# Will this change to a Trainium2 kernel pass its check?

The kernel runs 3 model parts in a row (bertl, mixerl, mpt1b) on the 8 cores of one Trainium2 chip. It is written with Tile and Bass and kept as a source tree under src/, which a build step joins into one file. The check builds it, runs it in the instruction-level simulator with the race detector on, and compares the outputs with a reference. The source before the change passes.

## The change

~~~diff
--- a/src/bertl/outproj.py
+++ b/src/bertl/outproj.py
@@ -3,6 +3,7 @@
 from src.common import norms
 from src.common.ctx import ALU
 from src.common.flip import flip_rows
+from src.common.layout import CHUNKS, Q
 from src.common.section import Section
 def _project(k, g, between):
     nc, a, s = k.nc, k.a, k.s
@@ -36,7 +37,7 @@
 def flip(k, g):
     a, s = k.a, k.s
     rows, pair = GROUPS[g][1], ROWS[g][3]
-    outs = [(slice(32 * c, 32 * c + 32), a[f"x1TA{c}"]) for c in range(3)] if g == "A" else [(slice(0, rows), a["x1TB"])]
+    outs = [(slice(Q * i, Q * j), a[f"x1TA{c}"]) for c, (i, j) in enumerate(CHUNKS)] if g == "A" else [(slice(0, rows), a["x1TB"])]
     marks = flip_rows(k, a["nrm" + g][:], rows, pair, [(part, out[:]) for part, out in outs])
     for (_, out), pieces in zip(outs, marks):
         for m in pieces:
--- a/src/bertl/plan.py
+++ b/src/bertl/plan.py
@@ -1,4 +1,5 @@
 from src.common.ctx import BF, F32
+from src.common.layout import CHUNKS
 PLAN = {
     "part": (4384, (128, 10, 2, 2), F32, 0, 1),
     "bv": (4544, (128, 128), BF, 0, 0),
@@ -40,10 +41,10 @@
 }
 for _i, _n in enumerate(("bo", "ga", "ba", "gm", "bm", "bd")):
     PLAN["r_" + _n] = (67584 + 2048 * _i, (96, 1024), BF, 0, 4 if _n in ("gm", "bm") else 2)
-for _i in range(3):
-    PLAN[f"x1TA{_i}"] = (206336 + 512 * _i, (128, 8, 32), BF, 1, 1)
-    PLAN[f"allxA{_i}"] = (88576 + 4096 * _i, (128, 8, 8, 32), BF, 0, 2)
-    PLAN[f"hidA{_i}"] = (203264 + 2048 * _i, (128, 4, 2, 128), BF, 2, 2)
+for _i, (_a, _b) in enumerate(CHUNKS):
+    PLAN[f"x1TA{_i}"] = (206336 + 256 * _a, (128, 8, 16 * (_b - _a)), BF, 1, 1)
+    PLAN[f"allxA{_i}"] = (88576 + 2048 * _a, (128, 8, 8, 16 * (_b - _a)), BF, 0, 2)
+    PLAN[f"hidA{_i}"] = (203264 + 1024 * _a, (128, 4, _b - _a, 128), BF, 2, 2)
 for _i in range(4):
     PLAN[f"p{_i}"] = (109056 + 2048 * _i, (128, 2, 512), BF, 1, 1)
 PLAN["ls"] = (117248, (128, 512), F32, 1, 1)
--- a/src/common/layout.py
+++ b/src/common/layout.py
@@ -2,6 +2,9 @@
 Q = 16
 ALL = ("core_a", "core_b", "hbm")
 GROUPS = [list(range(CORES))]
+CHUNKS = ((0, 1), (1, 2), (2, 4), (4, 6))
+def chunk(j):
+    return next((c, j - first) for c, (first, last) in enumerate(CHUNKS) if j < last)
 SHARDS = {
     "bertl_w_q": (None, ALL), "bertl_w_k": (None, ALL), "bertl_w_v": (None, ALL),
     "bertl_b_q": (ALL,), "bertl_b_k": (ALL,), "bertl_b_v": (ALL,),
--- a/src/common/mlp.py
+++ b/src/common/mlp.py
@@ -3,21 +3,32 @@
 def _pair(k):
     k.unit = (k.unit + 1) % 2
     return k.unit
-def up(k, w, x, hid, m, cols, col, wm=None):
+def _sum(k, bank, w, xs, wm, first, n):
+    kt = xs[0].shape[2]
+    for f in range(first, first + n):
+        rhs = xs[f // kt][:, :, f % kt, :]
+        mm = k.nc.tensor.matmul(bank, lhsT=w[:, f, wm * 128 : (wm + 1) * 128], rhs=rhs, start=f == 0, stop=f == kt * len(xs) - 1)
+    return mm
+def begin(k, w, xs, wm):
+    a, x, i = k.a, xs[0], _pair(k)
+    with Section(k, "up_begin") as s:
+        m = s.pe.mark(_sum(k, a.pairs[i][:, 0, : 8 * x.shape[3]], w, xs, wm, 0, x.shape[2]))
+        s.ends(m, w, x, a.pairs[i])
+    return i
+def up(k, w, x, hid, m, cols, col, wm=None, begun=None):
     nc, a = k.nc, k.a
-    i = _pair(k)
+    xs = x if isinstance(x, list) else [x]
+    i = _pair(k) if begun is None else begun
     wm = m if wm is None else wm
-    kt, n = x.shape[2], 8 * x.shape[3]
+    kt, n = xs[0].shape[2], 8 * xs[0].shape[3]
     with Section(k, "up") as s:
-        bank = a.pairs[i][:, 0, :n]
-        for f in range(kt):
-            mm = nc.tensor.matmul(bank, lhsT=w[:, f, wm * 128 : (wm + 1) * 128], rhs=x[:, :, f, :], start=f == 0, stop=f == kt - 1)
-        full = s.pe.mark(mm)
+        bank, first = a.pairs[i][:, 0, :n], 0 if begun is None else kt
+        full = s.pe.mark(_sum(k, bank, w, xs, wm, first, kt * len(xs) - first))
         s.act.wait(full)
         out = hid[:, m].rearrange("p j (r q) -> p r j q", q=16)
         b = cols[:, col + m : col + m + 1] if cols is not None else 0.0
         e = s.act.mark(nc.scalar.activation(out=out, in_=bank.rearrange("p (r j q) -> p r j q", r=8, q=16), func=ACT.Gelu_apprx_tanh, bias=b))
-        s.ends(full, w, x)
+        s.ends(full, w, *xs[begun is not None :])
         s.ends(e, a.pairs[i], hid, *([cols] if cols is not None else []))
 def down(k, w, hid, j, part):
     nc, a = k.nc, k.a
--- a/src/common/stream.py
+++ b/src/common/stream.py
@@ -49,10 +49,6 @@
     def open(self):
         self.gates += 1
         self.k.nc.tensor.nop().then_inc(self.gate_sem, 1)
-    def turn(self):
-        with self._section({}):
-            self.open()
-            self.k.nc.sync.wait_ge(self.gate_sem, self.gates)
     def later(self, src, columns, order=None):
         pieces = [iter(self._pieces(tensor, src, c0)) for tensor, c0 in columns]
         self.waiting += [next(pieces[i]) for i in order] if order else [x for p in pieces for x in p]
--- a/src/mixerl/channelnorm.py
+++ b/src/mixerl/channelnorm.py
@@ -1,6 +1,7 @@
 from src.common import norms
 from src.common.ctx import ALU
 from src.common.flip import flip_rows
+from src.common.layout import CHUNKS, Q
 from src.common.section import Section
 from src.mixerl.config import EPS
 def norm(k):
@@ -25,10 +26,10 @@
         s.ends(m, ln, a["n1"], a["x1m"])
 def flip(k):
     a = k.a
-    parts = [(slice(32 * i, 32 * i + 32), a[f"n1T{i}"][:]) for i in range(3)]
+    parts = [(slice(Q * first, Q * last), a[f"n1T{i}"][:]) for i, (first, last) in enumerate(CHUNKS)]
     with Section(k, "flip_c") as s:
         marks = flip_rows(k, a["n1"][:], 96, 3, parts)
-        for i in range(3):
+        for i in range(len(CHUNKS)):
             for m in marks[i]:
                 s.makes(m, a[f"n1T{i}"])
                 s.ends(m, a.pairs[3])
--- a/src/mixerl/plan.py
+++ b/src/mixerl/plan.py
@@ -1,4 +1,5 @@
 from src.common.ctx import BF, F32
+from src.common.layout import CHUNKS
 PLAN = {
     "wtu": (6144, (128, 6, 512), BF, 0, 3),
     "wtd": (12288, (128, 4, 768), BF, 0, 3),
@@ -16,10 +17,10 @@
     "n1": (196096, (96, 1024), BF, 3, 3),
     "y1": (204800, (96, 1024), BF, 4, 5),
 }
-for _i in range(3):
-    PLAN[f"n1T{_i}"] = (206848 + 512 * _i, (128, 8, 32), BF, 3, 4)
-    PLAN[f"alln{_i}"] = (88576 + 4096 * _i, (128, 8, 8, 32), BF, 3, 4)
-    PLAN[f"mhid{_i}"] = (109056 + 2048 * _i, (128, 4, 2, 128), BF, 4, 4)
+for _i, (_a, _b) in enumerate(CHUNKS):
+    PLAN[f"n1T{_i}"] = (206848 + 256 * _a, (128, 8, 16 * (_b - _a)), BF, 3, 4)
+    PLAN[f"alln{_i}"] = (88576 + 2048 * _a, (128, 8, 8, 16 * (_b - _a)), BF, 3, 4)
+    PLAN[f"mhid{_i}"] = (109056 + 1024 * _a, (128, 4, _b - _a, 128), BF, 4, 4)
 for _j, _at in enumerate((67584, 69632, 71680, 77824, 133632, 135680)):
     PLAN[f"mpart{_j}"] = (115200 + 2048 * _j, (128, 1024), BF, 4, 4)
     PLAN[f"mrp{_j}"] = (_at, (128, 1024), BF, 4, 4)
--- a/src/mpt1b/norm.py
+++ b/src/mpt1b/norm.py
@@ -18,11 +18,11 @@
                 mm = nc.tensor.matmul(bank[:, n * 64 : (n + 1) * 64], lhsT=a["pn"][:64, f : f + 128], rhs=a["ident"][:64, :64], start=True, stop=True)
             full = s.pe.mark(mm)
             src = bank.rearrange("p (f t two) -> p f t two", f=4, two=2)[:, :, :, 1]
-            dst = a["pnT"][:, 4 * half : 4 * half + 4, :]
+            dst = a[f"pnT{half}"][:]
             line = s.dve if half else s.act
             line.wait(full)
             e = line.mark(nc.vector.tensor_copy(out=dst, in_=src) if half else nc.scalar.copy(out=dst, in_=src))
-            s.makes(e, a["pnT"])
+            s.makes(e, a[f"pnT{half}"])
             s.ends(e, a.pairs[2])
         s.ends(full, a["pn"], a["ident"])
 
--- a/src/mpt1b/plan.py
+++ b/src/mpt1b/plan.py
@@ -1,16 +1,16 @@
 from src.common.ctx import BF, F32
 PLAN = {
     "odd": (6144, (128, 2, 128), BF, 4, 5),
-    "palln": (127488, (128, 8, 8, 32), BF, 4, 5),
     "fold0": (137728, (128, 512), F32, 4, 4),
     "fold1": (139776, (128, 512), F32, 4, 4),
     "phid": (96768, (128, 8, 2, 128), BF, 5, 5),
     "pn": (117248, (96, 1024), BF, 5, 5),
-    "pnT": (119296, (128, 8, 32), BF, 5, 5),
 }
 for _i, _at in enumerate((187904, 196096, 51200, 59392)):
     PLAN[f"pwd{_i}"] = (_at, (128, 8, 512), BF, 4, 5)
 for _i in range(2):
+    PLAN[f"palln{_i}"] = (127488 + 2048 * _i, (128, 8, 4, 32), BF, 4, 5)
+    PLAN[f"pnT{_i}"] = (119296 + 256 * _i, (128, 4, 32), BF, 5, 5)
     PLAN[f"pwu{_i}"] = (150016 + 16384 * _i, (128, 16, 512), BF, 2, 5)
 for _i in range(8):
     PLAN[f"prp{_i}"] = (100864 + 1024 * _i, (128, 512), BF, 5, 5)
--- a/src/schedule.py
+++ b/src/schedule.py
@@ -4,7 +4,7 @@
 from src.bertl import outproj, residual, secondnorm
 from src.bertl import plan as bertl_plan
 from src.bertl.attention import group_a, group_b
-from src.common import consts, gain, mlp, plan, rows, stream
+from src.common import consts, gain, layout, mlp, plan, rows, stream
 from src.common.arena import Arena, plan_of
 from src.common.ctx import Ctx
 from src.common.exchange import Link
@@ -58,7 +58,7 @@
     output.store(k, k.outs[i][rows, :], k.every[i][rows, :])
 def first_link(k):
     a = k.a
-    with Link(k, "attention", 5, [a[n][:] for n in ("recvA", "recvB", "allxA0", "allxA1", "allxA2")]) as link:
+    with Link(k, "attention", 6, [a[n][:] for n in ("recvA", "recvB", *(f"allxA{c}" for c in range(4)))]) as link:
         group_a(k)
         k.pid = k.nc.sync.partition_id()
         k.pid_both = k.nc.partition_id([EngineType.SP, EngineType.Activation])
@@ -66,7 +66,7 @@
         warm(k, 3, 3)
         outproj.project_a(k)
         group_b(k, lambda k: outproj.flip(k, "A"))
-        for c in range(3):
+        for c in range(4):
             link.gather(a[f"allxA{c}"][:], a[f"x1TA{c}"][:], "R p k t -> S p R k t")
         link.scatter(a["recvB"][:], a["mixB"][:], "R p S t -> S p R t")
         k.nc.scalar.preload_act_table_set("gelu_apprx_tanh_and_others")
@@ -78,23 +78,27 @@
     outs = [a[n][:] for n in ("allxB", *(f"rp{j}" for j in range(6)), "ht", "ot")]
     with Link(k, "tokens", 8, [*outs, k.every[0][0:768, :]]) as link:
         mpt1b_loads.up(k)
-        for m in range(4):
-            up(k, "wu", "allxA0", "hidA0", m, "bertl", drips=2 * (m == 3))
+        def units(c, ms, drips=0):
+            for m in ms:
+                up(k, "wu", f"allxA{c}", f"hidA{c}", m, "bertl", drips)
+        units(0, range(4))
+        units(1, range(4))
+        units(2, (0, 1), 3)
         outproj.project_b(k)
         k.stream.drip(4, opened=True)
-        for m in range(4):
-            up(k, "wu", "allxA1", "hidA1", m, "bertl", drips=1)
-        outproj.flip_b(k)
-        link.gather(a["allxB"][:], a["x1TB"][:], "R p k t -> S p R k t")
-        consts.columns(k, "vecs1", "cols1", 6)
-        consts.selectors(k)
-        residual.keep(k, "B")
+        units(2, (2, 3), 1)
         early = link.group(4)
         for j in range(6):
-            for m in {2: (0, 1), 3: (2, 3)}.get(j, ()):
-                up(k, "wu", "allxA2", "hidA2", m, "bertl")
-            down(k, "wd", f"hidA{j // 2}", j % 2, f"part{j}")
+            units(3, {2: (0, 1), 3: (2, 3)}.get(j, ()))
+            c, at = layout.chunk(j)
+            down(k, "wd", f"hidA{c}", at, f"part{j}")
             send_part(k, link, f"rp{j}", f"part{j}", early if j < 4 else None)
+            if j == 0:
+                outproj.flip_b(k)
+                link.gather(a["allxB"][:], a["x1TB"][:], "R p k t -> S p R k t")
+                consts.columns(k, "vecs1", "cols1", 6)
+                consts.selectors(k)
+                residual.keep(k, "B")
         for m in range(2):
             up(k, "wu", "allxB", "hidB", m, "bertl")
         secondnorm.add_kept(k, "A")
@@ -119,17 +123,15 @@
         link.scatter(a["ot"][:], a["o2"][:], "R (S q) j c -> S (j q) (R c)", hold=True, S=8, q=16)
 def third_link(k):
     a = k.a
-    outs = ("alln0", "alln1", "alln2", *(f"mrp{j}" for j in range(6)), *(f"rp{j}" for j in range(6, 10)), "palln")
-    with Link(k, "channels", 10, [*(a[n][:] for n in outs), k.every[0][768:1280, :], k.every[1][0:512, :]]) as link:
+    outs = (*(f"alln{c}" for c in range(4)), *(f"mrp{j}" for j in range(6)), *(f"rp{j}" for j in range(6, 10)), "palln0", "palln1")
+    with Link(k, "channels", 12, [*(a[n][:] for n in outs), k.every[0][768:1280, :], k.every[1][0:512, :]]) as link:
         down(k, "wd", "hidB", 2, "part8")
         channelnorm.norm(k)
-        k.stream.turn()
-        store_tiles(k, 0, 0, 3)
-        store_tiles(k, 0, 3, 6)
+        k.stream.drip(2)
         down(k, "wd", "hidB", 3, "part9")
         warm(k, 4, 0)
         channelnorm.flip(k)
-        for c in range(3):
+        for c in range(4):
             link.gather(a[f"alln{c}"][:], a[f"n1T{c}"][:], "R p k t -> S p R k t")
         channelnorm.keep(k)
         warm(k, 14, 0)
@@ -142,25 +144,32 @@
             if isinstance(name, tuple):
                 up(k, "cwu", f"alln{name[0]}", f"mhid{name[0]}", name[1], "mixerl", drips)
             else:
-                down(k, "cwd", f"mhid{name // 2}", name % 2, f"mpart{name}", drips)
+                c, at = layout.chunk(name)
+                down(k, "cwd", f"mhid{c}", at, f"mpart{name}", drips)
                 if name < 4:
                     send_part(k, link, f"mrp{name}", f"mpart{name}", early if name < 3 else None)
             for _ in range(n_folds):
                 fold.fold(k, next(folds))
         for c in range(2):
             for m in range(4):
-                unit((c, m), 1, drips=c)
-        unit((2, 0), 1, drips=1)
+                unit((c, m), 1)
+        for m in range(4):
+            unit((2, m), 1, drips=1 - m % 2)
+            if m % 2:
+                store_tiles(k, 0, m - 1, m + 1)
+        unit((3, 0), 1)
+        store_tiles(k, 0, 4, 6)
         for j in range(4):
-            unit(j, 1, drips=j < 3)
+            unit(j, j < 3, drips=j < 3)
         for m in range(1, 4):
-            unit((2, m), 1, drips=1)
+            unit((3, m), 0, drips=1)
         unit(4, 0, drips=1)
         finish.finish(k, 0, lambda made: norm.norm(k, made))
         unit(5, 0)
         secondnorm.add_kept(k, "B")
         norm.flip(k)
-        link.gather(a["palln"][:], a["pnT"][:], "R p k t -> S p R k t")
+        for h in range(2):
+            link.gather(a[f"palln{h}"][:], a[f"pnT{h}"][:], "R p k t -> S p R k t")
         last = link.group(2)
         for j in (4, 5):
             send_part(k, link, f"mrp{j}", f"mpart{j}", last)
@@ -175,8 +184,10 @@
     assert len(k.stream.waiting) <= 4
     copies = ((i, j, j + 1) for i, j in (*((1, j) for j in range(4)), *((0, j) for j in range(6, 10)), (1, 4), (1, 5)))
     with Link(k, "mpt", 15, [a[f"prp{i}"][:] for i in range(8)] + [k.every[1][512:768, :]] + [a[f"all_y2{p}{g}"][:] for p in "acb" for g in range(2)]) as link:
+        halves = [a[f"palln{h}"] for h in range(2)]
+        started = [mlp.begin(k, a["pwu0"], halves, m) for m in range(2)]
         for m in range(8):
-            mlp.up(k, a[f"pwu{m // 4}"], a["palln"], a["phid"], m, None, 0, wm=m % 4)
+            mlp.up(k, a[f"pwu{m // 4}"], halves, a["phid"], m, None, 0, wm=m % 4, begun=started[m] if m < 2 else None)
             k.stream.drip(m < 4)
             store_tiles(k, *next(copies))
             if m == 3:
~~~

## Review

The change splits group A gathers into four chunks, splits palln and pnT, removes Stream.turn and moves drips, stores and link groups. Which files make up src/, so that placement, stream and link code can be opened?

~~~text
$ wc -l src/*
    1 src/NAME
   78 src/bertl/attention.py
    8 src/bertl/config.py
   68 src/bertl/inproj.py
   30 src/bertl/loads.py
   61 src/bertl/outproj.py
   58 src/bertl/plan.py
   65 src/bertl/probs.py
   29 src/bertl/residual.py
   47 src/bertl/scores.py
   41 src/bertl/secondnorm.py
  206 src/build.py
   37 src/common/arena.py
   49 src/common/consts.py
   17 src/common/ctx.py
   35 src/common/exchange.py
   21 src/common/flip.py
   22 src/common/gain.py
   11 src/common/layout.py
   35 src/common/mlp.py
   23 src/common/norms.py
   10 src/common/order.py
    9 src/common/output.py
   19 src/common/plan.py
   29 src/common/rows.py
   59 src/common/section.py
   62 src/common/stream.py
    9 src/common/warm.py
    6 src/main.py
   40 src/mixerl/channelnorm.py
    6 src/mixerl/config.py
   29 src/mixerl/finish.py
    6 src/mixerl/loads.py
   25 src/mixerl/plan.py
   33 src/mixerl/tokenmix.py
   12 src/mixerl/tokennorm.py
    4 src/mpt1b/config.py
   34 src/mpt1b/finish.py
   13 src/mpt1b/fold.py
    4 src/mpt1b/loads.py
   27 src/mpt1b/norm.py
   23 src/mpt1b/plan.py
  204 src/schedule.py
 1605 total
~~~

The listing gave schedule.py 204 lines. What order do the second link and the third link hold before the change, in lines 80 to 159?

~~~text
$ cat -n src/schedule.py | sed -n '80,159p'
80	        mpt1b_loads.up(k)
81	        for m in range(4):
82	            up(k, "wu", "allxA0", "hidA0", m, "bertl", drips=2 * (m == 3))
83	        outproj.project_b(k)
84	        k.stream.drip(4, opened=True)
85	        for m in range(4):
86	            up(k, "wu", "allxA1", "hidA1", m, "bertl", drips=1)
87	        outproj.flip_b(k)
88	        link.gather(a["allxB"][:], a["x1TB"][:], "R p k t -> S p R k t")
89	        consts.columns(k, "vecs1", "cols1", 6)
90	        consts.selectors(k)
91	        residual.keep(k, "B")
92	        early = link.group(4)
93	        for j in range(6):
94	            for m in {2: (0, 1), 3: (2, 3)}.get(j, ()):
95	                up(k, "wu", "allxA2", "hidA2", m, "bertl")
96	            down(k, "wd", f"hidA{j // 2}", j % 2, f"part{j}")
97	            send_part(k, link, f"rp{j}", f"part{j}", early if j < 4 else None)
98	        for m in range(2):
99	            up(k, "wu", "allxB", "hidB", m, "bertl")
100	        secondnorm.add_kept(k, "A")
101	        for tiles in ([0, 1, 2, 3], [4], [5]):
102	            secondnorm.add_up(k, "A", tiles)
103	        secondnorm.second_norm(k, "A")
104	        rows_out(k, link, 0, 0, 3, a["y0A"][0:48])
105	        tokennorm.norm(k)
106	        link.scatter(a["ht"][:], a["h"][:], "R (j q) (S c) -> S (R q) j c", hold=True, S=8, q=16)
107	        rows_out(k, link, 0, 3, 6, a["y0A"][48:96])
108	        for m in range(2, 4):
109	            up(k, "wu", "allxB", "hidB", m, "bertl", drips=2)
110	        warm(k, 4, 0)
111	        for j in (6, 7):
112	            down(k, "wd", "hidB", j - 6, f"part{j}")
113	        mpt1b_loads.down(k)
114	        gain.fold(k, "cwu", "cols1", mixerl.COL["g_c0"], mixerl.COL["b_c0"], mixerl.COL["b_c0up"], 0)
115	        k.stream.drip(2)
116	        warm(k, 5, 0)
117	        tokenmix.up(k)
118	        tokenmix.down(k)
119	        link.scatter(a["ot"][:], a["o2"][:], "R (S q) j c -> S (j q) (R c)", hold=True, S=8, q=16)
120	def third_link(k):
121	    a = k.a
122	    outs = ("alln0", "alln1", "alln2", *(f"mrp{j}" for j in range(6)), *(f"rp{j}" for j in range(6, 10)), "palln")
123	    with Link(k, "channels", 10, [*(a[n][:] for n in outs), k.every[0][768:1280, :], k.every[1][0:512, :]]) as link:
124	        down(k, "wd", "hidB", 2, "part8")
125	        channelnorm.norm(k)
126	        k.stream.turn()
127	        store_tiles(k, 0, 0, 3)
128	        store_tiles(k, 0, 3, 6)
129	        down(k, "wd", "hidB", 3, "part9")
130	        warm(k, 4, 0)
131	        channelnorm.flip(k)
132	        for c in range(3):
133	            link.gather(a[f"alln{c}"][:], a[f"n1T{c}"][:], "R p k t -> S p R k t")
134	        channelnorm.keep(k)
135	        warm(k, 14, 0)
136	        behind = link.group(4)
137	        for j in range(6, 10):
138	            send_part(k, link, f"rp{j}", f"part{j}", behind)
139	        early = link.group(3)
140	        folds = iter(range(16))
141	        def unit(name, n_folds, drips=0):
142	            if isinstance(name, tuple):
143	                up(k, "cwu", f"alln{name[0]}", f"mhid{name[0]}", name[1], "mixerl", drips)
144	            else:
145	                down(k, "cwd", f"mhid{name // 2}", name % 2, f"mpart{name}", drips)
146	                if name < 4:
147	                    send_part(k, link, f"mrp{name}", f"mpart{name}", early if name < 3 else None)
148	            for _ in range(n_folds):
149	                fold.fold(k, next(folds))
150	        for c in range(2):
151	            for m in range(4):
152	                unit((c, m), 1, drips=c)
153	        unit((2, 0), 1, drips=1)
154	        for j in range(4):
155	            unit(j, 1, drips=j < 3)
156	        for m in range(1, 4):
157	            unit((2, m), 1, drips=1)
158	        unit(4, 0, drips=1)
159	        finish.finish(k, 0, lambda made: norm.norm(k, made))
~~~

The listing gave stream.py 62 lines, and the change deletes its turn method. How do gates, drips, later and opened count and wait there?

~~~text
$ cat -n src/common/stream.py | sed -n '1,62p'
1	HEAD, DRIP = 12, 4
2	class Stream:
3	    def __init__(self, k):
4	        self.k, self.n, self.waiting = k, 0, []
5	        self.rings = {n: [k.tc.alloc_semaphore(f"load{n}_{i}") for i in range(n)] for n in (HEAD, DRIP)}
6	        self.turns = dict.fromkeys(self.rings, 0)
7	        self.soft = k.tc.alloc_semaphore("load_soft")
8	        self.gate_sem, self.gates = k.tc.alloc_semaphore("gate"), 0
9	    def _next(self, ring, n=1):
10	        at = self.turns[ring]
11	        self.turns[ring] += n
12	        return [(at + i) % ring for i in range(n)]
13	    def _section(self, done):
14	        self.n += 1
15	        return self.k.tc.tile_critical(name=f"load{self.n}", done=done)
16	    def load(self, tensor, parts, queue=None):
17	        sem = self.soft if queue is self.k.nc.gpsimd else self.rings[HEAD][self._next(HEAD)[0]]
18	        with self._section({(sem, 16 * len(parts)): [tensor[:]]}):
19	            for out, src in parts:
20	                (queue or self.k.nc.sync).dma_start(out=out, in_=src).then_inc(sem, 16)
21	    def indirect(self, tensors, start):
22	        with self._section({(self.soft, 16): [t[:] for t in tensors]}):
23	            start().then_inc(self.soft, 16)
24	    def rows(self, pairs):
25	        sem = self.rings[HEAD][self._next(HEAD)[0]]
26	        with self._section({(sem, 16 * len(pairs)): [t[:] for t, _ in pairs]}):
27	            for tensor, src in pairs:
28	                self.k.nc.sync.dma_start(out=tensor[0:1, :], in_=src[:].unsqueeze(0)).then_inc(sem, 16)
29	    def _pieces(self, tensor, src, c0=0):
30	        kt, m = tensor.shape[1], tensor.shape[2]
31	        rows = src[:, c0 : c0 + m].rearrange("(k p) m -> p k m", p=128)
32	        step = max(1, 1024 // m)
33	        return [(tensor, tensor[:, i : i + step, :], rows[:, i : i + step, :]) for i in range(0, kt, step)]
34	    def _load(self, pieces, ring, gate=0):
35	        k, sems, counts, done = self.k, self.rings[ring], [0] * ring, {}
36	        with self._section(done):
37	            if gate:
38	                if gate > self.gates:
39	                    self.open()
40	                k.nc.sync.wait_ge(self.gate_sem, gate)
41	            for r, (tensor, out, src) in zip(self._next(ring, len(pieces)), pieces):
42	                if counts[r]:
43	                    k.nc.sync.wait_ge(sems[r], counts[r])
44	                k.nc.sync.dma_start(out=out, in_=src).then_inc(sems[r], 16)
45	                counts[r] += 16
46	                done.setdefault((sems[r], counts[r]), []).append(tensor[:])
47	    def weight(self, tensor, src):
48	        self._load(self._pieces(tensor, src), HEAD)
49	    def open(self):
50	        self.gates += 1
51	        self.k.nc.tensor.nop().then_inc(self.gate_sem, 1)
52	    def turn(self):
53	        with self._section({}):
54	            self.open()
55	            self.k.nc.sync.wait_ge(self.gate_sem, self.gates)
56	    def later(self, src, columns, order=None):
57	        pieces = [iter(self._pieces(tensor, src, c0)) for tensor, c0 in columns]
58	        self.waiting += [next(pieces[i]) for i in order] if order else [x for p in pieces for x in p]
59	    def drip(self, n=1, opened=False):
60	        if n and self.waiting:
61	            self._load(self.waiting[:n], DRIP, self.gates + (not opened))
62	            del self.waiting[:n]
~~~

The listing gave exchange.py 35 lines, and the change raises two Link sizes. How does a Link count gathers, scatters and groups against its size argument?

~~~text
$ cat -n src/common/exchange.py | sed -n '1,35p'
1	from src.common import layout
2	class Link:
3	    def __init__(self, k, name, sends, outs):
4	        self.k, self.name, self.n = k, name, 0
5	        self.guard = k.tc.collective(replica_groups=layout.GROUPS, shared_outs=outs, sems=sends)
6	    def __enter__(self):
7	        self.cc = self.guard.__enter__()
8	        self.k.link = self
9	        return self
10	    def __exit__(self, *exc):
11	        assert exc[0] or self.n == len(self.cc.sems), (self.name, self.n)
12	        return self.guard.__exit__(*exc)
13	    def group(self, n):
14	        self.n += 1
15	        return Group(self.cc.sems[self.n - 1], n)
16	    def _send(self, out, in_, hold, group, **word):
17	        group = group or self.group(1)
18	        inc = self.cc.remote_dma_broadcast_einops(out, in_, remote_sem=group.sem, **word)
19	        if group.add(inc, [out]) and hold is not None:
20	            self.cc.wait_inc(group.sem, group.total, acquire=group.outs, block_collective=hold)
21	        return group
22	    def landed(self, group):
23	        self.cc.wait_inc(group.sem, group.total, acquire=group.outs, block_collective=True)
24	    def scatter(self, out, in_, pattern, hold=False, group=None, **sizes):
25	        return self._send(out, in_, hold, group, rearrange=pattern, sizes=sizes or None)
26	    def gather(self, out, in_, pattern, hold=False, group=None, **sizes):
27	        return self._send(out, in_, hold, group, repeat=pattern, sizes=sizes or None)
28	class Group:
29	    def __init__(self, sem, n):
30	        self.sem, self.left, self.total, self.outs = sem, n, 0, []
31	    def add(self, inc, outs):
32	        self.left -= 1
33	        self.total += inc
34	        self.outs += outs
35	        return self.left == 0
~~~

The listing gave arena.py 37 lines, and the change alters offsets and names in three plans. How does the arena place tiles and tell when bytes pass to a later tile?

~~~text
$ cat -n src/common/arena.py | sed -n '1,37p'
1	from src.common.ctx import BF, F32, I32
2	BASE = 16512
3	SIZE = 212800
4	BYTES = {BF: 2, F32: 4, I32: 4}
5	def plan_of(layers):
6	    plan = {}
7	    for rows in layers:
8	        for name, row in rows.items():
9	            assert name not in plan, name
10	            plan[name] = row
11	    return plan
12	def check(plan):
13	    spans = []
14	    for name, (off, shape, dt, first, last) in plan.items():
15	        size = BYTES[dt]
16	        for n in shape[1:]:
17	            size *= n
18	        assert off % 32 == 0 and off + size <= SIZE, (name, off, size)
19	        spans.append((off, off + size, first, last, name))
20	    spans.sort()
21	    for i, (lo, hi, first, last, name) in enumerate(spans):
22	        for lo2, hi2, first2, last2, name2 in spans[i + 1 :]:
23	            if lo2 >= hi:
24	                break
25	            assert last < first2 or last2 < first, f"{name} [{lo}, {hi}) and {name2} [{lo2}, {hi2}) share bytes in one phase"
26	class Arena:
27	    def __init__(self, nc, plan):
28	        check(plan)
29	        self.nc, self.plan, self.placed = nc, plan, {}
30	        self.pairs = [nc.alloc_psum_tensor(f"pair{i}", [128, 2, 512], F32) for i in range(4)]
31	    def __getitem__(self, name):
32	        if name not in self.placed:
33	            off, shape, dt, _, _ = self.plan[name]
34	            self.placed[name] = self.nc.alloc_sbuf_tensor_at(name, list(shape), dt, offset=BASE + off)
35	        return self.placed[name]
36	    def bank(self, i):
37	        return self.pairs[i // 2][:, i % 2, :]
~~~

The listing gave bertl/plan.py 58 lines. Which byte ranges and stages lie beside the new x1TA, allxA and hidA tiles?

~~~text
$ cat -n src/bertl/plan.py | sed -n '1,58p'
1	from src.common.ctx import BF, F32
2	PLAN = {
3	    "part": (4384, (128, 10, 2, 2), F32, 0, 1),
4	    "bv": (4544, (128, 128), BF, 0, 0),
5	    "neg": (4800, (128, 10, 2), F32, 0, 0),
6	    "wo": (34816, (128, 8, 1024), BF, 0, 2),
7	    "hidB": (38912, (128, 4, 4, 128), BF, 3, 3),
8	    "wu": (51200, (128, 8, 512), BF, 0, 3),
9	    "wd": (59392, (128, 4, 1024), BF, 0, 3),
10	    "recvA": (86016, (128, 8, 96), BF, 0, 1),
11	    "recvB": (87552, (128, 8, 64), BF, 0, 2),
12	    "y0B": (86016, (64, 1024), BF, 4, 5),
13	    "allxB": (100864, (128, 8, 8, 64), BF, 0, 3),
14	    "xT0": (129536, (128, 8, 640), BF, 0, 0),
15	    "xT1": (139776, (128, 8, 640), BF, 0, 0),
16	    "s": (133632, (128, 1024), F32, 1, 3),
17	    "t": (137728, (128, 1024), F32, 1, 3),
18	    "s2": (141824, (128, 1024), F32, 1, 4),
19	    "t2": (145920, (128, 1024), F32, 2, 4),
20	    "wq": (150016, (128, 8, 128), BF, 0, 0),
21	    "wk": (152064, (128, 8, 128), BF, 0, 0),
22	    "wv": (154112, (128, 8, 128), BF, 0, 0),
23	    "q0": (156160, (128, 1280), BF, 0, 1),
24	    "q1": (158720, (128, 1280), BF, 0, 1),
25	    "k0": (161280, (128, 1280), BF, 0, 1),
26	    "k1": (163840, (128, 1280), BF, 0, 1),
27	    "v": (168960, (128, 10, 256), BF, 0, 1),
28	    "nm": (174080, (128, 10, 128), BF, 0, 1),
29	    "mixA": (176640, (128, 8, 96), BF, 0, 1),
30	    "mixB": (178176, (128, 8, 64), BF, 0, 1),
31	    "xbA": (183808, (96, 1024), F32, 0, 1),
32	    "xbB": (187904, (64, 1024), F32, 0, 2),
33	    "xoA": (202240, (96, 1024), BF, 0, 1),
34	    "xoB": (204288, (64, 1024), BF, 0, 1),
35	    "nrmB": (192000, (64, 1024), BF, 1, 2),
36	    "nrmA": (196096, (96, 1024), BF, 1, 1),
37	    "r_bab": (198144, (96, 1024), F32, 0, 2),
38	    "x1TB": (202240, (128, 8, 64), BF, 2, 2),
39	    "y0A": (209408, (96, 1024), BF, 2, 4),
40	}
41	for _i, _n in enumerate(("bo", "ga", "ba", "gm", "bm", "bd")):
42	    PLAN["r_" + _n] = (67584 + 2048 * _i, (96, 1024), BF, 0, 4 if _n in ("gm", "bm") else 2)
43	for _i in range(3):
44	    PLAN[f"x1TA{_i}"] = (206336 + 512 * _i, (128, 8, 32), BF, 1, 1)
45	    PLAN[f"allxA{_i}"] = (88576 + 4096 * _i, (128, 8, 8, 32), BF, 0, 2)
46	    PLAN[f"hidA{_i}"] = (203264 + 2048 * _i, (128, 4, 2, 128), BF, 2, 2)
47	for _i in range(4):
48	    PLAN[f"p{_i}"] = (109056 + 2048 * _i, (128, 2, 512), BF, 1, 1)
49	PLAN["ls"] = (117248, (128, 512), F32, 1, 1)
50	PLAN["rec"] = (119296, (128, 512), F32, 1, 1)
51	for _j in range(10):
52	    PLAN[f"x{_j}"] = (109056 + 2048 * _j, (128, 1024), BF, 0, 0)
53	for _j in range(6):
54	    PLAN[f"part{_j}"] = (109056 + 2048 * _j, (128, 1024), BF, 2, 3)
55	    PLAN[f"rp{_j}"] = (121344 + 2048 * _j, (128, 1024), BF, 1, 3)
56	for _j in range(4):
57	    PLAN[f"part{6 + _j}"] = (43008 + 2048 * _j, (128, 1024), BF, 3, 4)
58	    PLAN[f"rp{6 + _j}"] = (100864 + 2048 * _j, (128, 1024), BF, 4, 4)
~~~

The hazards are drip order against fold and weight readers, and the split palln bytes. What do the mpt1b sources hold on folds, queued loads and the plan?

~~~text
$ grep -rnE 'fold|later|pnT|PLAN|pwu|pwd|"odd|PIECES|LAG|pairs|order|drip' src/mpt1b
src/mpt1b/norm.py:15:            bank = a.pairs[2][:, half, :256]
src/mpt1b/norm.py:21:            dst = a["pnT"][:, 4 * half : 4 * half + 4, :]
src/mpt1b/norm.py:25:            s.makes(e, a["pnT"])
src/mpt1b/norm.py:26:            s.ends(e, a.pairs[2])
src/mpt1b/config.py:2:LAG = 3
src/mpt1b/config.py:3:PIECES = [(g, n) for g in range(2) for n in range(3)] + [(0, 3), (1, 3)]
src/mpt1b/plan.py:2:PLAN = {
src/mpt1b/plan.py:3:    "odd": (6144, (128, 2, 128), BF, 4, 5),
src/mpt1b/plan.py:5:    "fold0": (137728, (128, 512), F32, 4, 4),
src/mpt1b/plan.py:6:    "fold1": (139776, (128, 512), F32, 4, 4),
src/mpt1b/plan.py:9:    "pnT": (119296, (128, 8, 32), BF, 5, 5),
src/mpt1b/plan.py:12:    PLAN[f"pwd{_i}"] = (_at, (128, 8, 512), BF, 4, 5)
src/mpt1b/plan.py:14:    PLAN[f"pwu{_i}"] = (150016 + 16384 * _i, (128, 16, 512), BF, 2, 5)
src/mpt1b/plan.py:16:    PLAN[f"prp{_i}"] = (100864 + 1024 * _i, (128, 512), BF, 5, 5)
src/mpt1b/plan.py:17:    PLAN[f"ppart{_i}"] = (109056 + 1024 * _i, (128, 512), BF, 5, 5)
src/mpt1b/plan.py:19:    PLAN[f"all_y2a{_i}"] = (10240 + 2048 * _i, (128, 1024), BF, 5, 5)
src/mpt1b/plan.py:20:    PLAN[f"all_y2c{_i}"] = (14336 + 1024 * _i, (128, 512), BF, 5, 5)
src/mpt1b/plan.py:21:    PLAN[f"all_y2b{_i}"] = (16384 + 1024 * _i, (128, 512), BF, 5, 5)
src/mpt1b/plan.py:23:        PLAN[f"y2{_n}{_i}"] = (67584 + 768 * _i + 256 * _j, (128, 128), BF, 5, 5)
src/mpt1b/fold.py:4:def fold(k, i):
src/mpt1b/fold.py:7:    w, tmp = a[f"pwu{h}"], a[f"fold{i % 2}"]
src/mpt1b/fold.py:9:    with Section(k, f"fold{i}") as s:
src/mpt1b/finish.py:3:from src.mpt1b.config import PARTS, PIECES
src/mpt1b/finish.py:8:    with Section(k, "odd_rows") as s:
src/mpt1b/finish.py:15:            e = k.free[4 + g] = s.act.mark(nc.scalar.copy(out=a["odd"][:, g], in_=bank))
src/mpt1b/finish.py:17:        s.ends(e, a["odd"], a.pairs[2])
src/mpt1b/finish.py:24:        bank, prps = a.bank(i)[:, :128], [a[f"prp{PIECES.index((g, n))}"] for n in ns]
src/mpt1b/finish.py:31:        e = s.dve.mark(nc.vector.tensor_tensor(out=y2[:], in0=bank, in1=a["odd"][:, g], op=ALU.add))
src/mpt1b/finish.py:34:        s.ends(e, a["odd"], a.pairs[i // 2])
src/mpt1b/loads.py:2:    k.stream.later(k.ins["mpt1b_w_up"], [(k.a["pwu0"], 0), (k.a["pwu1"], 512)])
src/mpt1b/loads.py:4:    k.stream.later(k.ins["mpt1b_w_down"], [(k.a[f"pwd{i}"], 512 * i) for i in range(4)], [2, 2, 3, 0, 1, 0, 1, 0, 1, 0, 1, 2, 3, 2, 3, 3])
~~~

mpt1b/loads.py gives pwd order 2,2,3,0, and pwd3 stands at 59392, the start of wd. Who else calls later, drip or open in src?

~~~text
$ grep -rnE '\.later\(|\.drip\(|stream\.open|self\.open|waiting|gate_sem' src
src/mpt1b/loads.py:2:    k.stream.later(k.ins["mpt1b_w_up"], [(k.a["pwu0"], 0), (k.a["pwu1"], 512)])
src/mpt1b/loads.py:4:    k.stream.later(k.ins["mpt1b_w_down"], [(k.a[f"pwd{i}"], 512 * i) for i in range(4)], [2, 2, 3, 0, 1, 0, 1, 0, 1, 0, 1, 2, 3, 2, 3, 3])
src/bertl/outproj.py:57:        m = _norm(k, "B", _project(k, "B", k.stream.open))[1]
src/schedule.py:48:    k.stream.drip(drips)
src/schedule.py:51:    k.stream.drip(drips)
src/schedule.py:84:        k.stream.drip(4, opened=True)
src/schedule.py:115:        k.stream.drip(2)
src/schedule.py:175:    assert len(k.stream.waiting) <= 4
src/schedule.py:180:            k.stream.drip(m < 4)
src/common/stream.py:4:        self.k, self.n, self.waiting = k, 0, []
src/common/stream.py:8:        self.gate_sem, self.gates = k.tc.alloc_semaphore("gate"), 0
src/common/stream.py:39:                    self.open()
src/common/stream.py:40:                k.nc.sync.wait_ge(self.gate_sem, gate)
src/common/stream.py:51:        self.k.nc.tensor.nop().then_inc(self.gate_sem, 1)
src/common/stream.py:54:            self.open()
src/common/stream.py:55:            self.k.nc.sync.wait_ge(self.gate_sem, self.gates)
src/common/stream.py:58:        self.waiting += [next(pieces[i]) for i in order] if order else [x for p in pieces for x in p]
src/common/stream.py:60:        if n and self.waiting:
src/common/stream.py:61:            self._load(self.waiting[:n], DRIP, self.gates + (not opened))
src/common/stream.py:62:            del self.waiting[:n]
~~~

The src grep was complete: later is called from mpt1b/loads.py lines 2 and 4 and nowhere else. What do the docs state on tensors at fixed addresses, manual_schedule and tile_critical done?

~~~text
$ grep -rnE 'manual_schedule|alloc_sbuf_tensor_at|tile_critical|done=|overlap.*(tensor|address)|same bytes|bad read|other tensor|another tensor' docs
(library or docs, not printed)
~~~

The docs grep pointed to 02-tile.md line 154, on aliases. What follows for a read of wd after a load of pwd3?

~~~text
$ cat -n docs/trainium-docs/programming-models/02-tile.md | sed -n '145,182p'
(library or docs, not printed)
~~~

In the change the drip(2) of the third link is written before part9, which reads wd. Does any file of lib/concourse name a read after another tensor or tile was written on the same bytes?

~~~text
$ grep -rnE '(another|other|different|newer|later) (tensor|tile|allocation)('"'"'s)? .*(bytes|wrote|written|data|overw)|(bytes|data|memory) .*(another|newer|other) (tensor|tile)|[Rr]ead.{0,40}overwritten|[Uu]ninitialized (SBUF|PSUM|memory)|(stale|wrong) (data|tile|bytes)' lib/concourse
(library or docs, not printed)
~~~

The grep pointed to bass_interp_rust.pyi line 1166, which concerns bytes of an arena tile that a second tile has written since. To which reads does that rule apply: every operand read in the simulator, or a separate helper?

~~~text
$ cat -n lib/concourse/bass_interp_rust.pyi | sed -n '1110,1189p'
(library or docs, not printed)
~~~

bass_interp_rust.pyi lines 1158 to 1171 show a per-core SBUF shadow and a helper that raises when bytes were last written by a second tile; they did not show whether engine reads are checked so. Does the changed kernel read wd after pwd3 has overwritten it, and is it reported as a bad read?

## Verdict

1. The change moves drips and replaces stream.turn by drip(2) between part8 and part9.
2. mpt1b/loads.py line 2 queues 16 pieces for pwu0 and pwu1 (2 tensors, 16 k-tiles, step 2). The changed second link drips 2*3 + 4 + 2*1 + 2*2 = 16 before loads.down, against 2 + 4 + 4 + 2*2 = 14 before the change. So drip(2) of schedule.py line 115 takes pwd2 twice, no longer the last pwu pieces.
3. Order 2,2,3,0 in loads.py line 4 makes the new drip(2) load pwd3 and pwd0. pwd3 and wd both start at 59392, and the first pwd3 piece covers wd[:, 0]. Before, part9 (line 129) preceded every pwd3 load.
4. Now part9 reads wd afterwards. In the written order this is a read of foreign bytes. The function check in arena.py uses declared phases, not this order.
5. Closed: new chunk offsets keep their old spans; fold counts total 8+4+1+3 = 16; Link counts are 6, 8 and 12; 3 pieces remain, within the assert.
6. Open: whether the simulator names the foreign bytes (bad read, likely, given its shadow memory) or the output comparison does (wrong values).

Forecast: bad read.

## The check

~~~text
tile_stack_bertl_mixerl_mpt1b.py: 41 modules, 1466 lines
E   concourse.bass_interp.WorkerFailure: Worker process crashed during simulation: 1 (exit code 1), 3 (exit code 1), 4 (exit code 1), 5 (exit code 1), 7 (exit code 1), 8 (exit code 1)
E   Worker 1 raised RuntimeError: Attempt to read data for sbuf tensor timed_kernel/wd_304 (id: 46) accessed memory that's potentially conflicting with
E     - timed_kernel/pwd3_1985 (debug: Some(OpDebugInfo(OpDebugInfoData { op_name: None, tensorizer_id: None, filename: Some("tile_stack_bertl_mixerl_mpt1b.py"), lineno: Some(474), bass_funcname: Some("common_arena__Arena.__getitem__"), kernel_name: Some("test_tile_stack_bertl_mixerl_mpt1b:timed_kernel"), 
E    [len(self.mem_ids) = 200]
E   caused by RuntimeError: in instruction I-2206: OpDebugInfo(OpDebugInfoData { op_name: None, tensorizer_id: None, filename: Some("tile_stack_bertl_mixerl_mpt1b.py"), lineno: Some(878), bass_funcname: Some("common_mlp__down"), kernel_name: Some("test_tile_stack_bertl_mixerl_mpt1b:timed_kernel"), 
E   (The other workers' errors are in this exception's `raised`, and on stderr.)
1 failed
~~~

## Finding the cause

The message names wd read in common_mlp down beside a pwd3 write, the overlap forecast. Besides wd, which tiles of mixerl/plan.py lie on the bytes of pwd0 at 187904 and pwd3 at 59392, where the two third-link pieces go?

~~~text
$ cat -n src/mixerl/plan.py | sed -n '1,26p'
1	from src.common.ctx import BF, F32
2	from src.common.layout import CHUNKS
3	PLAN = {
4	    "wtu": (6144, (128, 6, 512), BF, 0, 3),
5	    "wtd": (12288, (128, 4, 768), BF, 0, 3),
6	    "cwu": (18432, (128, 8, 512), BF, 0, 4),
7	    "cwd": (26624, (128, 4, 1024), BF, 0, 4),
8	    "r_gt": (79872, (96, 1024), BF, 0, 4),
9	    "r_bt": (81920, (96, 1024), BF, 0, 4),
10	    "r_bcd": (83968, (96, 1024), BF, 0, 4),
11	    "ht": (4544, (128, 6, 128), BF, 1, 3),
12	    "ot": (194048, (96, 1024), BF, 1, 3),
13	    "x1m": (183808, (96, 1024), F32, 3, 4),
14	    "h": (187904, (96, 1024), BF, 3, 3),
15	    "h1": (189952, (128, 4, 128), BF, 3, 3),
16	    "o2": (190976, (128, 6, 128), BF, 3, 3),
17	    "n1": (196096, (96, 1024), BF, 3, 3),
18	    "y1": (204800, (96, 1024), BF, 4, 5),
19	}
20	for _i, (_a, _b) in enumerate(CHUNKS):
21	    PLAN[f"n1T{_i}"] = (206848 + 256 * _a, (128, 8, 16 * (_b - _a)), BF, 3, 4)
22	    PLAN[f"alln{_i}"] = (88576 + 2048 * _a, (128, 8, 8, 16 * (_b - _a)), BF, 3, 4)
23	    PLAN[f"mhid{_i}"] = (109056 + 1024 * _a, (128, 4, _b - _a, 128), BF, 4, 4)
24	for _j, _at in enumerate((67584, 69632, 71680, 77824, 133632, 135680)):
25	    PLAN[f"mpart{_j}"] = (115200 + 2048 * _j, (128, 1024), BF, 4, 4)
26	    PLAN[f"mrp{_j}"] = (_at, (128, 1024), BF, 4, 4)
~~~

What does the changed third link hold around drip(2), the part9 call and channelnorm.flip?

~~~text
$ cat -n src/schedule.py | sed -n '98,172p'
98	                link.gather(a["allxB"][:], a["x1TB"][:], "R p k t -> S p R k t")
99	                consts.columns(k, "vecs1", "cols1", 6)
100	                consts.selectors(k)
101	                residual.keep(k, "B")
102	        for m in range(2):
103	            up(k, "wu", "allxB", "hidB", m, "bertl")
104	        secondnorm.add_kept(k, "A")
105	        for tiles in ([0, 1, 2, 3], [4], [5]):
106	            secondnorm.add_up(k, "A", tiles)
107	        secondnorm.second_norm(k, "A")
108	        rows_out(k, link, 0, 0, 3, a["y0A"][0:48])
109	        tokennorm.norm(k)
110	        link.scatter(a["ht"][:], a["h"][:], "R (j q) (S c) -> S (R q) j c", hold=True, S=8, q=16)
111	        rows_out(k, link, 0, 3, 6, a["y0A"][48:96])
112	        for m in range(2, 4):
113	            up(k, "wu", "allxB", "hidB", m, "bertl", drips=2)
114	        warm(k, 4, 0)
115	        for j in (6, 7):
116	            down(k, "wd", "hidB", j - 6, f"part{j}")
117	        mpt1b_loads.down(k)
118	        gain.fold(k, "cwu", "cols1", mixerl.COL["g_c0"], mixerl.COL["b_c0"], mixerl.COL["b_c0up"], 0)
119	        k.stream.drip(2)
120	        warm(k, 5, 0)
121	        tokenmix.up(k)
122	        tokenmix.down(k)
123	        link.scatter(a["ot"][:], a["o2"][:], "R (S q) j c -> S (j q) (R c)", hold=True, S=8, q=16)
124	def third_link(k):
125	    a = k.a
126	    outs = (*(f"alln{c}" for c in range(4)), *(f"mrp{j}" for j in range(6)), *(f"rp{j}" for j in range(6, 10)), "palln0", "palln1")
127	    with Link(k, "channels", 12, [*(a[n][:] for n in outs), k.every[0][768:1280, :], k.every[1][0:512, :]]) as link:
128	        down(k, "wd", "hidB", 2, "part8")
129	        channelnorm.norm(k)
130	        k.stream.drip(2)
131	        down(k, "wd", "hidB", 3, "part9")
132	        warm(k, 4, 0)
133	        channelnorm.flip(k)
134	        for c in range(4):
135	            link.gather(a[f"alln{c}"][:], a[f"n1T{c}"][:], "R p k t -> S p R k t")
136	        channelnorm.keep(k)
137	        warm(k, 14, 0)
138	        behind = link.group(4)
139	        for j in range(6, 10):
140	            send_part(k, link, f"rp{j}", f"part{j}", behind)
141	        early = link.group(3)
142	        folds = iter(range(16))
143	        def unit(name, n_folds, drips=0):
144	            if isinstance(name, tuple):
145	                up(k, "cwu", f"alln{name[0]}", f"mhid{name[0]}", name[1], "mixerl", drips)
146	            else:
147	                c, at = layout.chunk(name)
148	                down(k, "cwd", f"mhid{c}", at, f"mpart{name}", drips)
149	                if name < 4:
150	                    send_part(k, link, f"mrp{name}", f"mpart{name}", early if name < 3 else None)
151	            for _ in range(n_folds):
152	                fold.fold(k, next(folds))
153	        for c in range(2):
154	            for m in range(4):
155	                unit((c, m), 1)
156	        for m in range(4):
157	            unit((2, m), 1, drips=1 - m % 2)
158	            if m % 2:
159	                store_tiles(k, 0, m - 1, m + 1)
160	        unit((3, 0), 1)
161	        store_tiles(k, 0, 4, 6)
162	        for j in range(4):
163	            unit(j, j < 3, drips=j < 3)
164	        for m in range(1, 4):
165	            unit((3, m), 0, drips=1)
166	        unit(4, 0, drips=1)
167	        finish.finish(k, 0, lambda made: norm.norm(k, made))
168	        unit(5, 0)
169	        secondnorm.add_kept(k, "B")
170	        norm.flip(k)
171	        for h in range(2):
172	            link.gather(a[f"palln{h}"][:], a[f"pnT{h}"][:], "R p k t -> S p R k t")
~~~

Which further tiles does common/plan.py place, and does any share bytes with pwd0 or pwd3 in the phases at hand?

~~~text
$ cat -n src/common/plan.py | sed -n '1,19p'
1	from src.common.ctx import BF, F32, I32
2	PLAN = {
3	    "ident": (0, (128, 128), BF, 0, 5),
4	    "ones": (256, (128, 128), BF, 0, 5),
5	    "sel": (1024, (128, 240), BF, 0, 5),
6	    "fin": (1504, (128, 184), BF, 0, 5),
7	    "pick": (1888, (64, 2, 184), BF, 0, 5),
8	    "s16": (2688, (128, 16), BF, 0, 5),
9	    "vecs0": (2816, (22, 128), BF, 0, 0),
10	    "vecs1": (3072, (46, 128), BF, 0, 2),
11	    "cols0": (3328, (128, 22), F32, 0, 3),
12	    "cols1": (3424, (128, 46), F32, 0, 5),
13	}
14	for _i, (_n, _w) in enumerate((("rows_of", 8), ("rows_tile", 1), ("rows_index", 1))):
15	    PLAN[_n] = (512 + 32 * _i, (128, _w), I32, 0, 0)
16	PLAN["bias"] = (672, (128, 8), BF, 0, 5)
17	PLAN["power"] = (640, (128, 1), F32, 0, 5)
18	for _i in range(8):
19	    PLAN[f"ln{_i}"] = (3616 + 96 * _i, (128, 24), F32, 0, 5)
~~~

Which tiles and PSUM pair does the changed channelnorm norm, flip and keep use around the point where the drip stands?

~~~text
$ cat -n src/mixerl/channelnorm.py | sed -n '1,41p'
1	from src.common import norms
2	from src.common.ctx import ALU
3	from src.common.flip import flip_rows
4	from src.common.layout import CHUNKS, Q
5	from src.common.section import Section
6	from src.mixerl.config import EPS
7	def norm(k):
8	    nc, a = k.nc, k.a
9	    ln, pair = a["ln5"], a.pairs[3]
10	    with Section(k, "channel_norm") as s:
11	        c, full = [slice(n * 512, (n + 1) * 512) for n in range(2)], []
12	        for x, last in (("y0A", False), ("ot", True)):
13	            for n in range(2):
14	                full.append(s.pe.mark(nc.tensor.matmul(pair[:96, n, :], lhsT=a["ident"][:96, :96], rhs=a[x][:, c[n]], start=not last, stop=last)))
15	        def keep(n, *after):
16	            s.act.wait(*after)
17	            return s.act.mark(nc.scalar.copy(out=a["x1m"][:, c[n]], in_=pair[:96, n, :]))
18	        marks = [norms.half_stats(k, ln, 0, pair[:96, 0, :], full[2])]
19	        marks.append(norms.half_stats(k, ln, 1, pair[:96, 1, :], keep(1, full[3])))
20	        kept = keep(0, marks[0])
21	        mean, r, _, m = norms.moments(k, ln, 96, EPS, *marks)
22	        for n in range(2):
23	            m = norms.center(k, s.dve, a["n1"][:, c[n]], a["x1m"][:, c[n]], mean, r, m, kept)
24	        s.ends(full[3], a["ot"], a["y0A"], a["ident"])
25	        s.ends(kept, pair)
26	        s.ends(m, ln, a["n1"], a["x1m"])
27	def flip(k):
28	    a = k.a
29	    parts = [(slice(Q * first, Q * last), a[f"n1T{i}"][:]) for i, (first, last) in enumerate(CHUNKS)]
30	    with Section(k, "flip_c") as s:
31	        marks = flip_rows(k, a["n1"][:], 96, 3, parts)
32	        for i in range(len(CHUNKS)):
33	            for m in marks[i]:
34	                s.makes(m, a[f"n1T{i}"])
35	                s.ends(m, a.pairs[3])
36	        s.ends(s.pe.last(), a["n1"], a["ident"])
37	def keep(k):
38	    a = k.a
39	    with Section(k, "keep_m") as s:
40	        m = s.dve.mark(k.nc.vector.tensor_tensor(out=a["x1m"][:], in0=a["x1m"][:], in1=a["r_bcd"][:], op=ALU.add))
41	        s.ends(m, a["x1m"], a["r_bcd"])
~~~

mixerl/plan.py showed h, h1, o2 and ot on bytes of pwd0; common/plan.py showed nothing near pwd0 or pwd3; channelnorm.norm line 24 ends the read of ot before the drip. Does the kernel pass with the drip behind part9?

The message names a read of wd in mlp.down whose bytes were last written through pwd3. wd and pwd3 both start at 59392 (bertl/plan.py, mpt1b/plan.py). The changed second link drips 6+4+2+4 = 16 pieces, all of pwu0 and pwu1, before mpt1b_loads.down, so drip(2) in line 119 of schedule.py takes both leading pwd2 pieces of the order 2,2,3,0. The drip(2) in line 130, which replaced stream.turn, then takes pwd3 and pwd0. It stands before line 131, down of part9, which still reads wd. So the load of pwd3 is written first, and part9's read of wd meets its bytes. Line 130 set it off.

~~~diff
--- a/src/schedule.py
+++ b/src/schedule.py
@@ -127,8 +127,7 @@
     with Link(k, "channels", 12, [*(a[n][:] for n in outs), k.every[0][768:1280, :], k.every[1][0:512, :]]) as link:
         down(k, "wd", "hidB", 2, "part8")
         channelnorm.norm(k)
-        k.stream.drip(2)
-        down(k, "wd", "hidB", 3, "part9")
+        down(k, "wd", "hidB", 3, "part9", drips=2)
         warm(k, 4, 0)
         channelnorm.flip(k)
         for c in range(4):
~~~

The kernel likely passes: part9 is then the last read of wd ahead of the first pwd3 load, and the pwd0 piece follows the read of ot in channelnorm.norm. The piece counts stay the same, with 3 left for the fourth link. A second fault in the parts not fully read remains possible.

~~~text
tile_stack_bertl_mixerl_mpt1b.py: 41 modules, 1465 lines
Relative error of output 0 in the simulator: 3.098e-03
Relative error of output 1 in the simulator: 4.506e-03
Relative error of output 2 in the simulator: 5.263e-03
1 passed
~~~

## Why

In src/bertl/plan.py and src/mpt1b/plan.py, wd and pwd3 both start at offset 59392. The changed second link drips 16 pieces, all of pwu0 and pwu1, before mpt1b_loads.down, so the drip(2) after gain.fold takes the two leading pwd2 pieces, and the drip(2) put in place of stream.turn takes one piece of pwd3 and one of pwd0. That drip stood before the down call for part9, which still reads wd. The failed run names a read of wd in common_mlp__down and, as potentially conflicting, pwd3. With only that drip moved behind part9, the kernel passed; the pwd0 piece moved too, but the message names pwd3. Here the kernel failed with the first pwd3 load written ahead of part9's read of wd, and passed with it written after, as before the change.

Read before the verdict: src/schedule.py:80-159, src/common/stream.py:1-62, src/common/exchange.py:1-35, src/common/arena.py:1-37, src/bertl/plan.py:1-58, docs/trainium-docs/programming-models/02-tile.md:145-182, lib/concourse/bass_interp_rust.pyi:1110-1189.
